# Will this change to a Trainium2 kernel pass its check?

The kernel runs 3 model parts in a row (qformer, siglip, santa) on the 8 cores of one Trainium2 chip. It is written with Tile and Bass and kept as a source tree under src/, which a build step joins into one file. The check builds it, runs it in the instruction-level simulator with the race detector on, and compares the outputs with a reference. The source before the change passes.

## The change

~~~diff
--- a/src/santa/layer.py
+++ b/src/santa/layer.py
@@ -12,18 +12,18 @@
     return gate
 def columns(kit, plan, wires, pack, received):
     with section(kit, "santa_project") as s:
-        turned = attention.turn_keys(s, plan, (2, 3, 4, 5), (0, 1, 6, 7))
+        joined = project.join(s, plan, 6)
+        project.start(s, plan)
+        turned = attention.turn_keys(s, plan, (0, 1, 2), (0, 1, 7))
         keys = attention.keep_keys(s, plan, turned, "act")
-        joined = project.join(s, plan, 4)
-        pace(s, 6, 3)
-        project.start(s, plan)
+        pace(s, 5, 3)
         arrived = project.arrive(s, plan, pack, received)
         s.wait("pe", joined)
         sent = project.project(s, plan, arrived)
         s.keep([sent], plan.sent)
-        s.banks(keys, 0, 1, 6, 7)
+        s.banks(keys, 0, 1, 7)
         s.banks([sent], 2, 3)
-        s.banks([joined], 4)
+        s.banks([joined], 6)
         s.rest(received, plan.hT, plan.w, plan.b, plan.k, plan.kT, pack.cols)
         s.rest(kit.consts.eye, kit.consts.ones)
     wires.post("qkv", [scatter(plan.received[:, :, :], plan.sent[:, :], "R (S b) n -> S b R n")])
@@ -32,16 +32,18 @@
     with section(kit, "santa_attention") as s:
         s.gate(delay=LEAVE)
         attention.start_scores(s, plan)
-        pace(s, 5, 0)
+        turned = attention.turn_keys(s, plan, (3, 4, 5), (0, 1, 7))
+        keys = attention.keep_keys(s, plan, turned, "act")
+        pace(s, 3, 2)
         *ready, values = attention.spread(s, plan)
         warm(s, 2, 0)
-        scored = attention.scores(s, plan, ready)
+        scored = attention.scores(s, plan, [*ready, *keys])
         exps, last, mixed = attention.attend(s, plan, scored, values)
         s.keep([mixed], plan.mix)
-        s.banks([mixed], 0, 3, 4)
+        s.banks([mixed], 0, 1, 3, 4)
         s.banks([exps[1]], 5, 6)
         s.banks([last], 7)
-        s.rest(plan.received, plan.q, plan.k_row, plan.kT, plan.v, plan.p, plan.pT, plan.own, plan.far)
+        s.rest(plan.received, plan.q, plan.k, plan.k_row, plan.kT, plan.v, plan.p, plan.pT, plan.own, plan.far)
         s.rest(*plan.soft.tensors, kit.consts.eye)
     wires.post("mix", [gather(plan.all_mix[:, :, :], plan.mix[:, :], ROWS)])
 def finish(kit, plan, wires, x):
--- a/src/santa/loads.py
+++ b/src/santa/loads.py
@@ -2,13 +2,14 @@
 from src.santa import config as c
 def source(kit, plan):
     ins = kit.ins
+    tiles = [ins["santa_" + name].rearrange("(k p) n -> k (p n)", p=128) for name in ("w_k", "w_v")]
+    spots = [plan.w_kv[i * c.TILES : (i + 1) * c.TILES, :] for i in range(2)]
+    yield "w_kv of santa", plan.w_kv, [*zip(spots, tiles)]
+    yield "w_q of santa", plan.w, [(plan.w[:, :, 0 : c.COLS], ins["santa_w_q"].rearrange("(k p) n -> p k n", p=128))]
     k, v = (ins[f"santa_{name}_past"][:, 0, :, :] for name in "kv")
     yield "k of santa", plan.k, [(plan.k[:, :, :, :], k.rearrange("(m i) (p j) e -> (i p) m j e", i=2, j=5))]
     pairs, rest = v[:, 0:256, :].rearrange("b (p j) e -> p b j e", j=2), v[:, 256:320, :].rearrange("b s e -> s b e")
     yield "v of santa", plan.v, [(plan.v[:, :, 0:2, :], pairs), (plan.v[0:64, :, 2, :], rest)]
-    tiles = [ins["santa_" + name].rearrange("(k p) n -> k (p n)", p=128) for name in ("w_k", "w_v")]
-    yield "w_kv of santa", plan.w_kv, [(plan.w_kv[:, i, :], tile) for i, tile in enumerate(tiles)]
-    yield "w_q of santa", plan.w, [(plan.w[:, :, 0 : c.COLS], ins["santa_w_q"].rearrange("(k p) n -> p k n", p=128))]
     yield by_rows("w_o of santa", plan.w_o, ins["santa_w_o"])
 def late_vectors(kit, pack):
     for name in ("g_a", "b_a"):
--- a/src/santa/plan.py
+++ b/src/santa/plan.py
@@ -7,9 +7,9 @@
         lay = kit.line_up
         for name, tensor in {
             **lay("a4", {"t_w": bf(128, c.TILES, c.COLS + 2 * c.THIN)}),
-            **lay("a2", {"w_kv": bf(c.TILES, 2, 128 * c.THIN)}),
             **lay("a3", {"t_k": bf(128, 6, 5, 128), "t_v": bf(128, c.BLOCK, 3, 128)}),
-            **lay("act", {"t_kT": bf(128, c.BLOCK, c.KEYS), "t_w_o": bf(128, c.TILES, c.COLS)}),
+            **lay("act", {"t_kT": bf(128, c.BLOCK, c.KEYS), "t_w_o": bf(128, c.TILES, c.COLS),
+                          "w_kv": bf(2 * c.TILES, 128 * c.THIN)}),
             **lay("kv", {"t_hT": bf(128, c.TILES, c.ROWS), "t_q": bf(128, c.BLOCK, 32), "k_row": bf(c.BLOCK, 128)}),
             **lay("row", {"t_p": bf(128, 2, c.KEYS), "t_pT": bf(128, 3, c.BLOCK * c.HEADS)}),
             **lay("row", {"far": bf(2, 6, c.KEYS)}, at=7168),
--- a/src/santa/project.py
+++ b/src/santa/project.py
@@ -4,11 +4,11 @@
     out, n = s.kit.f32(2)[: c.ROWS, : c.COLS + 2 * c.THIN], c.ROWS
     s.op("pe", (), s.kit.pe.matmul, out, s.kit.consts.ones[:, :n], plan.b[:, :], start=True, stop=False)
 def turn_kv(s, plan, bank):
-    spots = s.kit.bf16(bank)[:, : 2 * c.THIN * c.TILES].rearrange("p (i n k) -> p i n k", i=2, n=c.THIN)
-    return flips(s, [(spots[:, i, n, :], plan.w_kv[:, i, n :: c.THIN]) for i in range(2) for n in range(c.THIN)])
+    spots = s.kit.bf16(bank)[:, : 2 * c.THIN * c.TILES].rearrange("p (n i) -> p n i", n=c.THIN)
+    return flips(s, [(spots[:, n, :], plan.w_kv[:, n :: c.THIN]) for n in range(c.THIN)])
 def join(s, plan, bank):
-    turned = s.kit.bf16(bank)[:, : 2 * c.THIN * c.TILES].rearrange("p (n k) -> p k n", k=c.TILES)
-    return copy(s, "dve", plan.w[:, :, c.COLS :], turned)
+    turned = s.kit.bf16(bank)[:, : 2 * c.THIN * c.TILES].rearrange("p (n i k) -> p k i n", i=2, k=c.TILES)
+    return copy(s, "dve", plan.w[:, :, c.COLS :].rearrange("p k (i n) -> p k i n", i=2), turned)
 def arrive(s, plan, pack, received):
     grouped = received[:, 0:6, :].rearrange("p R (k r) -> p k R r", k=c.ONCE_TILES)
     marks = []
--- a/src/siglip/layer.py
+++ b/src/siglip/layer.py
@@ -1,7 +1,6 @@
 from src.common.exchange import gather, scatter
 from src.common.matmul import pace, preload, touch
 from src.common.order import LEAVE, section
-from src.santa import attention as keys_ahead
 from src.santa import config as after
 from src.santa import project
 from src.siglip import attention, close, fold, mlp
@@ -27,7 +26,7 @@
     wires.post("mix3", [scatter(plan.all_a[:, :, :], plan.mix_a[:, :, :], "R p S n -> S p R n"), thin])
 def feed_forward(kit, plan, wires, stream, all_y0):
     rows, sums, banks = (5, 6, 7), (3, 4, 2), (6, 7, 0, 1, 5)
-    stream.batch("v of santa", kit.lines.opened + 1)
+    stream.batch("w_q of santa", kit.lines.opened + 1)
     with section(kit, "siglip_feed_forward") as s:
         s.gate(delay=LEAVE)
         preload(s, kit.ACT.Gelu_apprx_tanh)
@@ -56,29 +55,26 @@
         s.rest(kit.consts.eye, kit.consts.power, kit.consts.eye4, kit.consts.ones, kit.consts.ones4, kit.consts.zeros)
     wires.post("parts3", [scatter(plan.parts[:, :], plan.part[:, :], "R (S r) n -> S (R r) n")])
 def hand_over(kit, plan, wires, stream, next_plan, gate):
-    stream.batch("w_q of santa", gate)
+    stream.batch("k of santa", gate)
     with section(kit, "siglip_fold") as s:
         preload(s, kit.ACT.Exp)
-        turned = keys_ahead.turn_keys(s, next_plan, (0, 1), (6, 7))
-        pace(s, 6, 0)
+        weights = project.turn_kv(s, next_plan, 6)
+        pace(s, 8, 0)
         summed, rows = fold.rows(s, plan, (3, 4, 2))
         s.keep(summed[2:], plan.parts)
-        pace(s, 2, 1)
-        s.wait("pe", *rows)
-        weights = project.turn_kv(s, next_plan, 4)
-        pace(s, 2, 1)
-        keys = keys_ahead.keep_keys(s, next_plan, turned, "act")
+        pace(s, 10, 1)
         done = fold.hand_over(s, plan, 5, after.EPS, rows)
         s.keep([done], plan.xn3T)
         s.keep(rows, plan.y1)
-        s.banks(rows, 3, 2)
-        s.banks([*rows, weights], 4)
+        s.banks(rows, 3, 2, 4)
+        s.banks([weights], 6)
         s.banks([done], 5)
-        s.banks(keys, 6, 7)
-        s.rest(plan.y1, plan.wide, next_plan.k, next_plan.kT, next_plan.w_kv, *plan.stats.tensors[:4])
+        s.rest(plan.y1, plan.wide, next_plan.w_kv, *plan.stats.tensors[:4])
         s.rest(kit.consts.fold, kit.consts.eye, kit.consts.power)
     wires.post("xn3", [gather(plan.all_xn3T[:, :, :], plan.xn3T[:, :], "R p n -> S p R n")])
+    stream.batch("v of santa", kit.lines.opened + 1)
     with section(kit, "siglip_widen") as s:
+        s.gate(delay=LEAVE)
         s.keep([fold.widen(s, plan)], plan.y1_wide, plan.y1)
     wires.post("cols3", [scatter(plan.x2_cols[:, :], plan.y1_wide[:, :], "R r (S n) -> S (R r) n")])
 def rows_out(kit, plan, wires):
~~~

## Review

The diff moves w_kv from line a2 to line act in src/santa/plan.py and gives it 2 * c.TILES partitions. The question for this read of that file: which tensors share the lines act, a2, a3 and a4?

~~~text
$ cat -n src/santa/plan.py | sed -n '1,60p'
1	from src.common.arena import BF16, F32
2	from src.common.softmax import Soft
3	from src.santa import config as c
4	class Plan:
5	    def __init__(self, kit, vec_at):
6	        bf = lambda *shape: (list(shape), BF16)
7	        lay = kit.line_up
8	        for name, tensor in {
9	            **lay("a4", {"t_w": bf(128, c.TILES, c.COLS + 2 * c.THIN)}),
10	            **lay("a2", {"w_kv": bf(c.TILES, 2, 128 * c.THIN)}),
11	            **lay("a3", {"t_k": bf(128, 6, 5, 128), "t_v": bf(128, c.BLOCK, 3, 128)}),
12	            **lay("act", {"t_kT": bf(128, c.BLOCK, c.KEYS), "t_w_o": bf(128, c.TILES, c.COLS)}),
13	            **lay("kv", {"t_hT": bf(128, c.TILES, c.ROWS), "t_q": bf(128, c.BLOCK, 32), "k_row": bf(c.BLOCK, 128)}),
14	            **lay("row", {"t_p": bf(128, 2, c.KEYS), "t_pT": bf(128, 3, c.BLOCK * c.HEADS)}),
15	            **lay("row", {"far": bf(2, 6, c.KEYS)}, at=7168),
16	            **lay(
17	                "wire",
18	                {
19	                    "t_sent": bf(c.ROWS, c.COLS + 2 * c.THIN),
20	                    "received": bf(c.BLOCK, 8, c.COLS + 2 * c.THIN),
21	                    "t_mix": bf(128, c.HEADS * c.BLOCK),
22	                    "t_all_mix": bf(128, 8, c.HEADS * c.BLOCK),
23	                    "t_y2": bf(c.ROWS, c.COLS),
24	                },
25	                at=22080,
26	            ),
27	            **lay("out", {"t_all_y2": bf(c.ROWS, 8, c.COLS)}),
28	        }.items():
29	            setattr(self, name.removeprefix("t_"), tensor)
30	        rows = {"t_b": bf(1, c.COLS + 2 * c.THIN), "t_b_o": bf(1, c.COLS)}
31	        rows |= {"own": bf(2, 32), "own32": ([2, 32], F32)}
32	        self.b, self.b_o, self.own, self.own32 = lay("vec", rows, vec_at).values()
33	        self.soft = Soft(kit, "sa", "vec", vec_at + 2048, 128, 2)
34	    def posts(self, before):
35	        return {
36	            "y1": [before.all_y1[:, :, :, :]],
37	            "qkv": [self.received[:, :, :]],
38	            "mix": [self.all_mix[:, :, :]],
39	            "y2": [self.all_y2[:, :, :]],
40	        }
41	def constants(s, plan):
42	    pool = s.kit.pool
43	    own = plan.own32[:, :].rearrange("p (j g) -> p j g", j=2)
44	    blank = s.op("pool", (), pool.memset, own, 0.0)
45	    select = {"out": own, "in_": own, "compare_op": s.kit.ALU.not_equal, "fill": 1.0, "base": 0}
46	    made = s.op("pool", [blank], pool.affine_select, **select, pattern=[[-1, 2], [0, 16]], channel_multiplier=1)
47	    done = s.op("pool", [made], pool.tensor_copy, plan.own[:, :], plan.own32[:, :])
48	    s.keep([done], plan.own, plan.own32)
49	def distances(s, plan):
50	    pool, new = s.kit.pool, plan.far[:, :, c.PAST :]
51	    s.op("pool", (), pool.memset, plan.far[:, :, : c.PAST], 0.0)
52	    blank = s.op("pool", (), pool.memset, new, c.FAR)
53	    select = {"out": new, "in_": new, "compare_op": s.kit.ALU.not_equal, "fill": 0.0, "base": 0}
54	    select |= {"pattern": [[2, 6], [-1, c.BLOCK]], "channel_multiplier": 1}
55	    s.keep([s.op("pool", [blank], pool.affine_select, **select)], plan.far)
~~~

In src/santa/plan.py w_kv would stand on line act at line 12 after t_kT and t_w_o, and line_up, bound to lay at line 7, does the placing; the import at line 1 points to src/common/arena.py. The question for this grep over src: where is line_up defined?

~~~text
$ grep -rnE 'line_up|lay\(|"(act|a2|a3|a4|a1)"|bank_tiles|def banks|def rest|def keep\b|def gate|LEAVE =|def batch|\.batch\(|def pace|def flips|def spread|def turn_keys' src
src/schedule.py:38:        stream.batch("w_ck", flight=5)
src/schedule.py:77:            small(s, line, "act", loads)
src/common/norm.py:10:        self.tensors = list(kit.line_up(zone, {f"{name}_{k}": f32(n) for k, n in sizes}, at).values())
src/common/norm.py:35:    if engine == "act":
src/common/norm.py:36:        return s.op("act", after, kit.act.activation, out, in_, ACT.Identity, bias=stats.nm, scale=stats.rs)
src/common/kit.py:15:        self.place, self.line_up = self.arena.place, self.arena.line_up
src/common/arena.py:6:    "act": 21760,
src/common/arena.py:8:    "a1": 22528,
src/common/arena.py:9:    "a2": 26880,
src/common/arena.py:10:    "a3": 18432,
src/common/arena.py:11:    "a4": 9216,
src/common/arena.py:40:    def line_up(self, zone, items, at=0):
src/common/stream.py:5:    def batch(self, until, gate=None, flight=RING):
src/common/order.py:2:ENGINES = ("pe", "act", "dve", "pool")
src/common/order.py:4:LEAVE = 2400
src/common/order.py:17:        self.engines = {"pe": kit.pe, "act": kit.act, "dve": kit.dve, "pool": kit.pool, "sp": kit.sp}
src/common/order.py:32:    def gate(self, *marks, delay=0):
src/common/order.py:38:    def keep(self, marks, *tensors):
src/common/order.py:45:    def rest(self, *tensors):
src/common/order.py:47:    def banks(self, marks, *numbers):
src/common/consts.py:7:        at = kit.line_up(
src/common/matmul.py:12:def flips(s, moves, after=(), base=0):
src/common/matmul.py:26:    if engine == "act":
src/common/matmul.py:27:        return s.op("act", after, s.kit.act.activation, out, in_, ACT.Identity, bias=col)
src/common/matmul.py:34:    mark = s.op("act", after, s.kit.act.activation, consts.spill[:, :], consts.zeros[:, 0:1], func)
src/common/matmul.py:50:def pace(s, rounds, bank):
src/common/matmul.py:64:    if engine == "act":
src/common/matmul.py:65:        return s.op("act", after, s.kit.act.activation, out, in_, ACT.Identity, bias=bias, scale=gain)
src/common/matmul.py:68:    if scale is not None and engine != "act":
src/common/matmul.py:70:    if engine == "act":
src/common/matmul.py:71:        return s.op("act", after, s.kit.act.activation, out, in_, ACT.Copy, scale=1.0 if scale is None else scale)
src/common/softmax.py:8:        placed = kit.line_up(zone, {f"{name}_{k}": ([rows, n], F32) for k in ("nb", "sm", "rc")}, at)
src/common/softmax.py:19:    return s.op("act", after, call, p, scores, ACT.Exp, bias=soft.nb[rows, cols], scale=scale, accum_out=soft.sm[rows, cols])
src/qformer/selfattn.py:31:    k_a_out = add_col(s, "act", plan.k_a[:, :], k_a, plan.cols_self[:, 2:3], [k_a_done])
src/qformer/selfattn.py:32:    k_b_out = add_col(s, "act", plan.k_b[:, :], k_b, plan.cols_self[LOW, 3:4], [k_b_done])
src/qformer/selfattn.py:54:    v_out = copy(s, "act", plan.v[:, 1, :], v_1[0], [v_1[1]])
src/qformer/selfattn.py:58:    banks, engines, turned = (4, 0, 5), ("dve", "dve", "act"), []
src/qformer/selfattn.py:85:        add_col(s, "act", out[:, 128:192], second, bias[:, 1:2], [marks[2]]),
src/qformer/cross.py:28:def spread(s, plan, h, exp):
src/qformer/layer.py:14:        for engine in ("act", "dve"):
(120 lines in all)
~~~

The grep put line_up at src/common/arena.py line 40 and the numbers act 21760 in line 6, a1 22528, a2 26880, a3 18432 and a4 9216; the other placements were cut at 40 lines. The questions for this read: are those numbers sizes or offsets, and does line_up check a zone's bound?

~~~text
$ cat -n src/common/arena.py | sed -n '1,60p'
1	from concourse import mybir
2	BF16, F32 = mybir.dt.bfloat16, mybir.dt.float32
3	ZONES = {
4	    "const": 5120,
5	    "vec": 26624,
6	    "act": 21760,
7	    "a0": 22528,
8	    "a1": 22528,
9	    "a2": 26880,
10	    "a3": 18432,
11	    "a4": 9216,
12	    "kv": 7168,
13	    "row": 11264,
14	    "wire": 33792,
15	    "out": 4096,
16	}
17	BANKS = ((0, 1), (2,), (3,), (4, 5), (6, 7))
18	class Arena:
19	    def __init__(self, nc, slab):
20	        self.nc, self.base, self.at = nc, slab, {}
21	        offset = 0
22	        for name, size in ZONES.items():
23	            self.at[name] = (offset, size)
24	            offset += size
25	        self.size = offset
26	        self.banks = {}
27	        for group in BANKS:
28	            name = "bank" + "".join(map(str, group))
29	            self.banks |= dict.fromkeys(group, nc.alloc_psum_tensor(name, [128, 512 * len(group)], F32))
30	    @staticmethod
31	    def total():
32	        return sum(ZONES.values())
33	    def place(self, name, zone, at, shape, dtype=BF16):
34	        start, size = self.at[zone]
35	        need = mybir.dt.size(dtype)
36	        for n in shape[1:]:
37	            need *= n
38	        assert at % 32 == 0 and at + need <= size, (name, zone, at, need, size)
39	        return self.nc.alloc_sbuf_tensor_at(name, list(shape), dtype, offset=self.base + start + at)
40	    def line_up(self, zone, items, at=0):
41	        placed = {}
42	        for name, (shape, dtype) in items.items():
43	            placed[name] = self.place(name, zone, at, shape, dtype)
44	            need = mybir.dt.size(dtype)
45	            for n in shape[1:]:
46	                need *= n
47	            at += (need + 31) // 32 * 32
48	        return placed
49	    def f32(self, bank):
50	        first = next(group[0] for group in BANKS if bank in group)
51	        return self.banks[bank][:, (bank - first) * 512 : (bank - first + 1) * 512]
52	    def bf16(self, bank):
53	        return self.f32(bank).bitcast(BF16)
54	    def wide(self, bank):
55	        assert any(len(group) == 2 and group[0] == bank for group in BANKS)
56	        return self.banks[bank][:, :]
~~~

The numbers of src/common/arena.py are zone sizes; offsets accumulate from line 21, line 38 asserts at + need <= size, and place hands out a fixed SBUF offset, so tensors of one zone can share bytes. From the w_kv hunk, the question: which placements lie on zone act, and what is the value of TILES?

~~~text
$ grep -rnE '^(BLOCK|KEYS|TILES|COLS|THIN|PAST|ONCE_TILES|HEADS|ROWS|[A-Z_, ]+)\b.* = .*[0-9]|(lay|line_up|place|small|Soft|Stats|put)\(.*"act", *(\{|[0-9a-z])|^ +"act",$' src
src/schedule.py:65:    at = [load[0] for load in loads].index(name) + 1
src/schedule.py:75:        read = s.op("dve", (), kit.dve.memset, three.own32[:, ds(kit.half["dve"], 1)], 0.0)
src/schedule.py:77:            small(s, line, "act", loads)
src/schedule.py:81:        blank = s.op("pool", [built], kit.pool.memset, three.all_y2[:, :, :], 0.0)
src/common/norm.py:8:        f32 = lambda n: ([rows, n], F32)
src/common/norm.py:9:        sizes = (("st", 6 * chunks), ("mv", 2), ("ve", 1), ("rs", 1), ("nm", 1))
src/common/norm.py:10:        self.tensors = list(kit.line_up(zone, {f"{name}_{k}": f32(n) for k, n in sizes}, at).values())
src/common/norm.py:26:    kit, rows = s.kit, stats.rs.shape[0]
src/common/norm.py:28:    seen = s.op("dve", [seen], kit.dve.tensor_scalar, stats.ve, stats.mv[:, 1:2], eps, None, ALU.add)
src/common/norm.py:41:    tiles, done = n // 128, normalize(s, "dve", stats, normed, part, [root])
src/common/norm.py:42:    turned = s.kit.bf16(bank)[:, : tiles * rows]
src/common/norm.py:43:    moves = [(turned[:, t * rows : (t + 1) * rows], normed[:, columns(t)]) for t in range(tiles)]
src/common/kit.py:16:        self.f32, self.bf16, self.wide = self.arena.f32, self.arena.bf16, self.arena.wide
src/common/kit.py:20:        self.half[engine] = getattr(self, engine).partition_id() % 2
src/common/mesh.py:3:CORES = 8
src/common/arena.py:17:BANKS = ((0, 1), (2,), (3,), (4, 5), (6, 7))
src/common/arena.py:21:        offset = 0
src/common/arena.py:50:        first = next(group[0] for group in BANKS if bank in group)
src/common/stream.py:4:        self.kit, self.todo, self.turn = kit, list(loads), 0
src/common/stream.py:12:                name, tensor, parts = self.todo.pop(0)
src/common/stream.py:33:        mark = s.mark(line, s.engines[queue].dma_start(dst, src), 16)
src/common/stream.py:38:    tiles = tensor[:, :, :].rearrange("p (c j) n -> p c j n", j=3)
src/common/stream.py:39:    rows = src.rearrange("(c p j) n -> p c j n", p=128, j=3)
src/common/stream.py:44:    rows, n = tensor.shape[0], src.shape[0]
src/common/stream.py:45:    src = src.unsqueeze(0)
src/common/order.py:3:RING = 8
src/common/order.py:4:LEAVE = 2400
src/common/order.py:5:VECTORS = 3
src/common/order.py:10:        self.gate, self.opened = tc.alloc_semaphore("gate"), 0
src/common/order.py:20:        self.count[line] = self.count.get(line, 0) + by
src/common/rows.py:2:CHUNK = 384
src/common/rows.py:9:        mark = chain(s, region(s.kit, bank), [(ones[:, :128], bias[:, at])], stop=False)
src/common/consts.py:6:        square, row = ([128, 128], BF16), ([1, 512], BF16)
src/common/consts.py:24:        self.read_only = (self.eye, self.eye4, self.ones, self.ones4, self.fold, self.power, self.zeros)
src/common/consts.py:26:        self.quarter = (self.ones4, self.eye4)
src/common/consts.py:29:        zeros = s.op("dve", (), dve.memset, self.zeros[:, :], 0.0)
src/common/consts.py:32:        rows = s.op("dve", (), dve.memset, self.power[:, :], -0.5)
src/common/consts.py:38:        pool, dve, eye32, fold32 = kit.pool, kit.dve, self.eye32[:, :], self.fold32[:, :]
src/common/consts.py:39:        zero = s.op("pool", (), pool.memset, eye32, 0.0)
src/common/consts.py:44:        eye = s.op("dve", [diagonal], dve.tensor_copy, self.eye[:, :], eye32)
(371 lines in all)
~~~

The act placements and the value of TILES were not shown, since the pattern met too many lines. src/schedule.py line 81 memsets three.all_y2 on pool and line 65 indexes loads by name. The question for this read, from the reordered loads: in which order do batches and layers run?

~~~text
$ cat -n src/schedule.py | sed -n '24,96p'
24	from src.siglip.loads import source as siglip_source
25	from src.siglip.plan import Plan as SiglipPlan
26	def run(tc, ins, outs):
27	    with tc.nc.sbuf_tensor("slab", [128, Arena.total()], mybir.dt.uint8), tc.manual_schedule():
28	        kit = Kit(tc, ins, outs, tc.nc.sbuf_base - Arena.total())
29	        kit.consts = Consts(kit)
30	        one = QformerPlan(kit)
31	        two = SiglipPlan(kit, one.end)
32	        three = SantaPlan(kit, two.end)
33	        loads = [*qformer_source(kit, one), *siglip_source(kit, two), *santa_source(kit, three)]
34	        vectors = [*qformer_vectors(kit, one, two.pack), *siglip_vectors(kit, two), *santa_vectors(kit, two.pack)]
35	        stream = Stream(kit, between(loads, vectors, "w_co"))
36	        wires = Exchange(kit, one.posts())
37	        start(kit, one, two, three)
38	        stream.batch("w_ck", flight=5)
39	        qformer.self_attention(kit, one, wires)
40	        qformer.source_rows(kit, one, stream)
41	        qformer.first_close(kit, one, wires, stream)
42	        qformer.cross_start(kit, one, wires, stream)
43	        qformer.cross_attention(kit, one, wires)
44	        plain([*siglip_rows(kit, two), *santa_rows(kit, three)], kit)
45	        qformer.feed_forward(kit, one, wires, stream, two.pack)
46	        qformer.hand_over(kit, one, wires, stream)
47	        wires.close()
48	        wires = Exchange(kit, two.posts(one))
49	        qformer.rows_out(kit, one, wires)
50	        siglip.attend(kit, two, wires, one.all_xn0T)
51	        qformer.output(kit, one, wires)
52	        siglip.feed_forward(kit, two, wires, stream, one.all_y0)
53	        gate = santa.prepare(kit, three)
54	        siglip.hand_over(kit, two, wires, stream, three, gate)
55	        wires.close()
56	        wires = Exchange(kit, three.posts(two))
57	        santa.columns(kit, three, wires, two.pack, two.all_xn3T)
58	        siglip.rows_out(kit, two, wires)
59	        santa.attend(kit, three, wires, stream)
60	        siglip.output(kit, two, wires)
61	        santa.finish(kit, three, wires, two.x2_cols)
62	        wires.close()
63	        santa.output(kit, three)
64	def between(loads, vectors, name):
65	    at = [load[0] for load in loads].index(name) + 1
66	    return [*loads[:at], ("vec2", None, vectors), *loads[at:]]
67	def plain(loads, kit):
68	    assert len(loads) == 6
69	    for _, dst, src in loads:
70	        kit.sp.dma_start(dst, src)
71	def start(kit, one, two, three):
72	    with section(kit, "start") as s:
73	        zeros = kit.consts.fill(s)
74	        kit.read_half("dve")
75	        read = s.op("dve", (), kit.dve.memset, three.own32[:, ds(kit.half["dve"], 1)], 0.0)
76	        for line, loads in zip(("vec0", "vec1"), early_vectors(kit, one)):
77	            small(s, line, "act", loads)
78	        built = kit.consts.build(s)
79	        preload(s, kit.ACT.Exp, [zeros])
80	        two.pack.clear(s)
81	        blank = s.op("pool", [built], kit.pool.memset, three.all_y2[:, :, :], 0.0)
82	        s.keep([blank], three.all_y2)
83	        s.wait("pool", read)
84	        santa_constants(s, three)
85	    kit.fixed = {id(t) for t in kit.consts.read_only}
~~~

The diff's stream.batch calls in src/siglip/layer.py take new load names, and the grep put batch at src/common/stream.py line 5. The questions for this read: on which queue does each load start, and what does the gate argument make the queue wait for?

~~~text
$ cat -n src/common/stream.py | sed -n '1,52p'
1	from src.common.order import RING, section
2	class Stream:
3	    def __init__(self, kit, loads):
4	        self.kit, self.todo, self.turn = kit, list(loads), 0
5	    def batch(self, until, gate=None, flight=RING):
6	        kit, started = self.kit, []
7	        with section(kit, "stream") as s:
8	            if gate is not None:
9	                kit.sp.wait_ge(kit.lines.gate, gate)
10	            name, vectors = None, {}
11	            while name != until:
12	                name, tensor, parts = self.todo.pop(0)
13	                if name.startswith("vec"):
14	                    vectors.setdefault(name, []).extend(t for t, _, _ in parts)
15	                    for _, dst, src in parts:
16	                        s.mark(name, kit.sp.dma_start(dst, src), 16)
17	                    continue
18	                marks = []
19	                for dst, src in parts:
20	                    line = f"load{self.turn % RING}"
21	                    self.turn += 1
22	                    if len(started) >= flight:
23	                        s.wait("sp", started[-flight])
24	                    started.append(s.mark(line, kit.sp.dma_start(dst, src), 16))
25	                    marks.append(started[-1])
26	                s.keep(marks, tensor)
27	            for line, tensors in vectors.items():
28	                s.keep([(line, s.count[line])], *unique(tensors))
29	def unique(tensors):
30	    return {id(tensor): tensor for tensor in tensors}.values()
31	def small(s, line, queue, loads):
32	    for _, dst, src in loads:
33	        mark = s.mark(line, s.engines[queue].dma_start(dst, src), 16)
34	    s.keep([mark], *unique(tensor for tensor, _, _ in loads))
35	def by_rows(name, tensor, src):
36	    return name, tensor, [(tensor[:, :, :], src.rearrange("(k p) n -> p k n", p=128))]
37	def by_threes(name, tensor, src, pieces=slice(None)):
38	    tiles = tensor[:, :, :].rearrange("p (c j) n -> p c j n", j=3)
39	    rows = src.rearrange("(c p j) n -> p c j n", p=128, j=3)
40	    return name, tensor, [(tiles[:, pieces, :, :], rows[:, pieces, :, :])]
41	def by_blocks(name, tensor, src):
42	    return name, tensor, [(tensor[:, :, :], src.rearrange("(p k) n -> p k n", p=128))]
43	def row(tensor, src, at=0):
44	    rows, n = tensor.shape[0], src.shape[0]
45	    src = src.unsqueeze(0)
46	    return tensor, tensor[:, at : at + n], src if rows == 1 else src.to_broadcast([rows, n])
~~~

src/schedule.py lines 52-60 show siglip.feed_forward, santa.prepare, siglip.hand_over, santa.columns, siglip.rows_out, santa.attend; stream.py lines 8-26 start loads on sp after one gate wait when a gate is given, in list order. The open hazards are the act and a4 bytes under earlier tenants, banks 6, 0, 1 and 4, and the gates. The question: what do siglip's sections release, and when?

~~~text
$ cat -n src/siglip/layer.py | sed -n '8,87p'
8	from src.siglip import config as c
9	def attend(kit, plan, wires, received):
10	    with section(kit, "siglip_attention") as s:
11	        pace(s, 11, 0)
12	        arrived = attention.arrive(s, plan, received)
13	        q_out, k_out, v_done, scored = attention.project(s, plan, arrived)
14	        turned, exps, mixed = attention.attend(s, plan, scored, v_done)
15	        evacuated, copied = attention.send_copies(s, plan, mixed)
16	        s.keep(copied, plan.mix_a, plan.mix_b)
17	        for n, bank in enumerate((1, 2, 5, 6)):
18	            s.banks([turned[n]], bank)
19	        s.banks([evacuated[0]], 4)
20	        s.banks([evacuated[1]], 3)
21	        s.banks([exps[3]], 7, 0)
22	        s.keep(arrived[-2:], received)
23	        s.rest(plan.hT, plan.w_q, plan.w_k, plan.w_v, plan.q, plan.k, plan.v, plan.p, plan.pT)
24	        s.rest(plan.pack.cols, *plan.soft.tensors)
25	        s.rest(kit.consts.eye)
26	    thin = scatter(plan.all_b[:, :], plan.mix_b[:, :, :], "R i S n -> S (R i) n")
27	    wires.post("mix3", [scatter(plan.all_a[:, :, :], plan.mix_a[:, :, :], "R p S n -> S p R n"), thin])
28	def feed_forward(kit, plan, wires, stream, all_y0):
29	    rows, sums, banks = (5, 6, 7), (3, 4, 2), (6, 7, 0, 1, 5)
30	    stream.batch("v of santa", kit.lines.opened + 1)
31	    with section(kit, "siglip_feed_forward") as s:
32	        s.gate(delay=LEAVE)
33	        preload(s, kit.ACT.Gelu_apprx_tanh)
34	        picked = close.pick(s, plan, all_y0)
35	        close.residual(s, plan, rows, picked, lambda: pace(s, 2, 0))
36	        mlp.start(s, plan, sums)
37	        touch(s, 0, plan.w_thin[:, 0:384])
38	        pace(s, 4, 0)
39	        close.first(s, plan, 0)
40	        projected = close.project(s, plan, rows)
41	        kept, normed = close.norm(s, plan, rows, (0, 1, 7), projected, lambda: pace(s, 7, 1))
42	        hid = [mlp.up(s, plan, 0, banks[0], each=normed), mlp.up(s, plan, 1, banks[1])]
43	        mlp.residual(s, plan, sums, kept)
44	        for m in range(2, c.HIDDEN_TILES):
45	            hid.append(mlp.up(s, plan, m, banks[m % 5], [hid[m - 5]] if m >= 5 else ()))
46	            mlp.down(s, plan, m - 2, sums, hid[m - 2])
47	        for m in (c.HIDDEN_TILES - 2, c.HIDDEN_TILES - 1):
48	            summed = mlp.down(s, plan, m, sums, hid[m])
49	        out = mlp.finish(s, plan, sums, summed)
50	        s.keep(out, plan.part)
51	        for mark, bank in zip(out, sums):
52	            s.banks([mark], bank)
53	        s.banks([hid[-1]], *banks)
54	        s.rest(plan.x1, plan.xn, plan.hmT, plan.hid, plan.all_a, plan.all_b, plan.w_o, plan.w_thin, plan.w_up)
55	        s.rest(plan.w_down_a, plan.w_down_b, all_y0, plan.x, plan.b_o, plan.b_down, plan.pack.cols, *plan.stats.tensors)
56	        s.rest(kit.consts.eye, kit.consts.power, kit.consts.eye4, kit.consts.ones, kit.consts.ones4, kit.consts.zeros)
57	    wires.post("parts3", [scatter(plan.parts[:, :], plan.part[:, :], "R (S r) n -> S (R r) n")])
58	def hand_over(kit, plan, wires, stream, next_plan, gate):
59	    stream.batch("w_q of santa", gate)
60	    with section(kit, "siglip_fold") as s:
61	        preload(s, kit.ACT.Exp)
62	        turned = keys_ahead.turn_keys(s, next_plan, (0, 1), (6, 7))
63	        pace(s, 6, 0)
64	        summed, rows = fold.rows(s, plan, (3, 4, 2))
65	        s.keep(summed[2:], plan.parts)
66	        pace(s, 2, 1)
67	        s.wait("pe", *rows)
68	        weights = project.turn_kv(s, next_plan, 4)
69	        pace(s, 2, 1)
70	        keys = keys_ahead.keep_keys(s, next_plan, turned, "act")
71	        done = fold.hand_over(s, plan, 5, after.EPS, rows)
72	        s.keep([done], plan.xn3T)
73	        s.keep(rows, plan.y1)
74	        s.banks(rows, 3, 2)
75	        s.banks([*rows, weights], 4)
76	        s.banks([done], 5)
77	        s.banks(keys, 6, 7)
78	        s.rest(plan.y1, plan.wide, next_plan.k, next_plan.kT, next_plan.w_kv, *plan.stats.tensors[:4])
79	        s.rest(kit.consts.fold, kit.consts.eye, kit.consts.power)
80	    wires.post("xn3", [gather(plan.all_xn3T[:, :, :], plan.xn3T[:, :], "R p n -> S p R n")])
81	    with section(kit, "siglip_widen") as s:
82	        s.keep([fold.widen(s, plan)], plan.y1_wide, plan.y1)
83	    wires.post("cols3", [scatter(plan.x2_cols[:, :], plan.y1_wide[:, :], "R r (S n) -> S (R r) n")])
84	def rows_out(kit, plan, wires):
85	    halves = slice(0, 16), slice(16, 32)
86	    wires.to_first("y1", lambda rank: [(plan.all_y1[t, rank, :, :], plan.y1[halves[t], :]) for t in range(2)])
87	def output(kit, plan, wires):
~~~

The question for this read, from the hunks of src/santa/layer.py: which section does prepare open to return its gate, which tensors does it release, and when does attend load w_o?

~~~text
$ cat -n src/santa/layer.py | sed -n '1,80p'
1	from src.common.exchange import gather, scatter
2	from src.common.matmul import pace, touch, warm
3	from src.common.order import LEAVE, section
4	from src.santa import attention, close, project
5	from src.santa.plan import distances
6	ROWS = "R p n -> S p R n"
7	def prepare(kit, plan):
8	    with section(kit, "santa_prepare") as s:
9	        gate = s.gate(delay=LEAVE)
10	        s.keep([s.op("pool", (), kit.pool.memset, plan.q[:, :, :], 0.0)], plan.q)
11	        distances(s, plan)
12	    return gate
13	def columns(kit, plan, wires, pack, received):
14	    with section(kit, "santa_project") as s:
15	        turned = attention.turn_keys(s, plan, (2, 3, 4, 5), (0, 1, 6, 7))
16	        keys = attention.keep_keys(s, plan, turned, "act")
17	        joined = project.join(s, plan, 4)
18	        pace(s, 6, 3)
19	        project.start(s, plan)
20	        arrived = project.arrive(s, plan, pack, received)
21	        s.wait("pe", joined)
22	        sent = project.project(s, plan, arrived)
23	        s.keep([sent], plan.sent)
24	        s.banks(keys, 0, 1, 6, 7)
25	        s.banks([sent], 2, 3)
26	        s.banks([joined], 4)
27	        s.rest(received, plan.hT, plan.w, plan.b, plan.k, plan.kT, pack.cols)
28	        s.rest(kit.consts.eye, kit.consts.ones)
29	    wires.post("qkv", [scatter(plan.received[:, :, :], plan.sent[:, :], "R (S b) n -> S b R n")])
30	def attend(kit, plan, wires, stream):
31	    stream.batch("w_o of santa", kit.lines.opened + 1)
32	    with section(kit, "santa_attention") as s:
33	        s.gate(delay=LEAVE)
34	        attention.start_scores(s, plan)
35	        pace(s, 5, 0)
36	        *ready, values = attention.spread(s, plan)
37	        warm(s, 2, 0)
38	        scored = attention.scores(s, plan, ready)
39	        exps, last, mixed = attention.attend(s, plan, scored, values)
40	        s.keep([mixed], plan.mix)
41	        s.banks([mixed], 0, 3, 4)
42	        s.banks([exps[1]], 5, 6)
43	        s.banks([last], 7)
44	        s.rest(plan.received, plan.q, plan.k_row, plan.kT, plan.v, plan.p, plan.pT, plan.own, plan.far)
45	        s.rest(*plan.soft.tensors, kit.consts.eye)
46	    wires.post("mix", [gather(plan.all_mix[:, :, :], plan.mix[:, :], ROWS)])
47	def finish(kit, plan, wires, x):
48	    with section(kit, "santa_close") as s:
49	        warm(s, 2, 2)
50	        close.residual(s, plan, x)
51	        touch(s, 2, plan.w_o[:, 15, :])
52	        pace(s, 8, 2)
53	        done = close.project(s, plan)
54	        s.keep([done], plan.y2)
55	        s.banks([done], 1, 2)
56	        s.rest(x, plan.all_mix, plan.w_o, plan.b_o, kit.consts.eye, kit.consts.ones)
57	    wires.to_first("y2", lambda rank: [(plan.all_y2[:, rank, :], plan.y2[:, :])])
58	def output(kit, plan):
59	    kit.sp.dma_start(kit.outs[2][:, :].rearrange("p (R n) -> p R n", R=8), plan.all_y2[:, :, :])
~~~

siglip/layer.py line 54 releases hid, hmT and the others only at the end of siglip_feed_forward, and santa_prepare, which opens its gate without waiting for a mark, stands after it in program order; santa line 31 loads w_o at its own gate. The question for this grep: which siglip tensors lie on act and a4?

~~~text
$ grep -rnE '^(BLOCK|KEYS|TILES|COLS|THIN|PAST|HIDDEN|WIDE|X|ROWS|HIDDEN_TILES|SEQ|DIM|[A-Z][A-Z_0-9]*(, [A-Z][A-Z_0-9]*)*) += |lay\(|place\(|zone|"[a-z_0-9A-Z]+": (bf|f32|\()|bf\(' src/siglip
src/siglip/config.py:1:DIM = 1152
src/siglip/config.py:2:TILES = DIM // 128
src/siglip/config.py:3:ONCE = 768
src/siglip/config.py:4:HALF = 128
src/siglip/config.py:5:POSITIONS = 256
src/siglip/config.py:6:HEAD = 72
src/siglip/config.py:7:HEADS = 2
src/siglip/config.py:8:COLS = HEAD * HEADS
src/siglip/config.py:9:THIN = COLS - 128
src/siglip/config.py:10:HIDDEN = 1076
src/siglip/config.py:11:HIDDEN_TILES = 9
src/siglip/config.py:12:SCALE = 0.11785113
src/siglip/config.py:13:EPS = 1e-6
src/siglip/config.py:14:ONCE_TILES = ONCE // 128
src/siglip/config.py:15:PACKED = {
src/siglip/config.py:23:WIDE = dict.fromkeys(("g_a", "b_a", "g_m", "b_m"), 3)
src/siglip/config.py:24:EARLY_UP = 2
src/siglip/config.py:25:EARLY_DOWN = 5
src/siglip/close.py:6:CHUNKS = rows.cuts(3)
src/siglip/plan.py:11:            **lay("a4", {f"w_{n}": bf(128, c.TILES, c.COLS) for n in "qkv"}),
src/siglip/plan.py:12:            **lay("a2", {"s_w_o": bf(128, 8, c.DIM), "w_thin": bf(128, c.DIM)}),
src/siglip/plan.py:13:            **lay("a1", {"s_w_up": bf(128, c.TILES, c.HIDDEN)}),
src/siglip/plan.py:14:            **lay("a0", {"w_down_a": bf(128, c.EARLY_DOWN, c.DIM), "w_down_b": bf(128, c.HIDDEN_TILES - c.EARLY_DOWN, c.DIM)}),
src/siglip/plan.py:15:            **lay(
src/siglip/plan.py:18:                    "hT": bf(128, c.TILES, c.POSITIONS),
src/siglip/plan.py:19:                    "s_q": bf(c.HEAD, c.HEADS, c.POSITIONS),
src/siglip/plan.py:20:                    "s_k": bf(c.HEAD, c.HEADS, c.POSITIONS),
src/siglip/plan.py:21:                    "s_v": bf(128, 2, 3 * c.HEAD),
src/siglip/plan.py:22:                    "s_p": bf(128, 4, c.POSITIONS),
src/siglip/plan.py:23:                    "s_pT": bf(128, c.HEADS, 2, c.POSITIONS),
src/siglip/plan.py:26:            **lay("kv", {"s_xn": bf(128, c.DIM), "hmT": bf(128, c.TILES, c.HALF), "s_hid": bf(128, c.HIDDEN_TILES, c.HALF)}),
src/siglip/plan.py:27:            **lay("row", {"x": bf(128, c.ONCE), "x1": bf(128, c.DIM), "wide": bf(16, c.DIM)}),
src/siglip/plan.py:28:            **lay("wire", {"s_mix_a": bf(128, 8, c.HALF), "s_mix_b": bf(c.THIN, 8, c.HALF), "s_all_a": bf(128, 8, c.HALF),
src/siglip/plan.py:29:                           "s_all_b": bf(128, c.HALF), "s_part": bf(128, c.DIM), "s_parts": bf(128, c.DIM)}, at=22080),
src/siglip/plan.py:30:            **lay("wire", {"xn3T": bf(128, 16 * c.TILES), "all_xn3T": bf(128, 8, 16 * c.TILES), "x2_cols": bf(128, 256),
src/siglip/plan.py:31:                           "y1_wide": bf(16, 2048), "y1": bf(32, c.DIM)}),
src/siglip/plan.py:37:        vectors = {"s_b_o": bf(1, c.DIM), "s_b_down": bf(1, c.DIM)}
src/siglip/plan.py:38:        self.b_o, self.b_down = lay("vec", vectors, at).values()
src/siglip/fold.py:5:TWICE = 896
src/siglip/attention.py:4:DIMS = slice(0, c.HEAD)
(41 lines in all)
~~~

The hazards turn on what gate, keep, rest and banks do, and the first grep put them at src/common/order.py lines 32 to 47. The question for this read: does the semaphore count of a section's gate match a section opened later?

~~~text
$ cat -n src/common/order.py | sed -n '1,75p'
1	from contextlib import contextmanager
2	ENGINES = ("pe", "act", "dve", "pool")
3	RING = 8
4	LEAVE = 2400
5	VECTORS = 3
6	class Lines:
7	    def __init__(self, tc):
8	        names = [*ENGINES, *(f"load{k}" for k in range(RING)), *(f"vec{k}" for k in range(VECTORS))]
9	        self.semaphores = {name: tc.alloc_semaphore(name) for name in names}
10	        self.gate, self.opened = tc.alloc_semaphore("gate"), 0
11	def whole(tensor):
12	    return tensor[tuple(slice(None) for _ in tensor.shape)]
13	class Section:
14	    def __init__(self, kit, lines, done):
15	        self.kit, self.lines, self.done = kit, lines, done
16	        self.count, self.reached, self.first, self.fixed = {}, {}, None, {}
17	        self.engines = {"pe": kit.pe, "act": kit.act, "dve": kit.dve, "pool": kit.pool, "sp": kit.sp}
18	    def mark(self, line, ins, by=1):
19	        ins.then_inc(self.lines[line], by)
20	        self.count[line] = self.count.get(line, 0) + by
21	        self.first = self.first or (line, self.count[line])
22	        return line, self.count[line]
23	    def wait(self, engine, *marks):
24	        for mark in marks:
25	            line, n = mark
26	            if self.reached.get((engine, line), 0) < n:
27	                self.engines[engine].wait_ge(self.lines[line], n)
28	                self.reached[engine, line] = n
29	    def op(self, engine, after, call, *args, **kwargs):
30	        self.wait(engine, *after)
31	        return self.mark(engine, call(*args, **kwargs))
32	    def gate(self, *marks, delay=0):
33	        self.wait("pool", *marks)
34	        lines = self.kit.lines
35	        self.kit.pool.nop(**({"cycle_cnt": delay} if delay else {})).then_inc(lines.gate, 1)
36	        lines.opened += 1
37	        return lines.opened
38	    def keep(self, marks, *tensors):
39	        for t in tensors:
40	            if id(t) in self.kit.fixed:
41	                self.fixed[id(t)] = t
42	        for line, n in marks:
43	            more = [whole(t) for t in tensors if id(t) not in self.fixed]
44	            self.done.setdefault((self.lines[line], n), []).extend(more)
45	    def rest(self, *tensors):
46	        self.keep([*self.count.items()], *tensors)
47	    def banks(self, marks, *numbers):
48	        self.keep(marks, *(self.kit.arena.banks[k] for k in numbers))
49	@contextmanager
50	def section(kit, name):
51	    done = {}
52	    with kit.tc.tile_critical(name=name, done=done):
53	        s = Section(kit, kit.lines.semaphores, done)
54	        yield s
55	        s.rest()
56	        if s.fixed:
57	            line, n = s.first
58	            done.setdefault((s.lines[line], n), []).extend(whole(t) for t in s.fixed.values())
~~~

The santa_attention hunk puts turn_keys on banks 0, 1 and 7 between start_scores and spread, and this file is named by the import in src/santa/layer.py line 4. The question for this read: which banks do start_scores, spread, scores and attend write and read?

~~~text
$ cat -n src/santa/attention.py | sed -n '1,80p'
1	from src.common.matmul import chain, copy, flips, warm
2	from src.common.softmax import expo, inverse, peak, share
3	from src.santa import config as c
4	LAST = slice(0, c.KEYS - 256)
5	NEW = slice(64, 64 + c.BLOCK)
6	def turn_keys(s, plan, pairs, banks):
7	    turned = []
8	    for m, number in zip(pairs, banks):
9	        bank = s.kit.bf16(number)[:, : 5 * 128]
10	        done = flips(s, [(bank[:, j * 128 : (j + 1) * 128], plan.k[:, m, j, :]) for j in range(5)])
11	        turned.append((m, bank.rearrange("p (j i n) -> p i n j", j=5, i=2), done))
12	    return turned
13	def keep_keys(s, plan, turned, engine):
14	    marks = []
15	    for m, bank, done in turned:
16	        for i in range(2):
17	            out = plan.kT[:, 2 * m + i, : c.PAST].rearrange("p (n j) -> p n j", j=5)
18	            mark = copy(s, engine, out, bank[:, i, :, :], [done])
19	        marks.append(mark)
20	    return marks
21	def spread(s, plan):
22	    kit, thin = s.kit, c.THIN
23	    part = lambda at: plan.received[:, :, c.COLS + at : c.COLS + at + thin]
24	    row = copy(s, "act", plan.k_row[:, :].rearrange("p (R n) -> p R n", R=8), part(0))
25	    values = part(thin).unsqueeze(1).to_broadcast([c.BLOCK, c.BLOCK, 8, thin])
26	    v_out = copy(s, "act", plan.v[NEW, :, 2, :].rearrange("p b (R n) -> p b R n", R=8), values)
27	    heads = kit.bf16(3)[:, : c.HEADS * c.BLOCK]
28	    own = [plan.received[:, g // 2, g % 2 * 128 : g % 2 * 128 + 128] for g in range(c.HEADS)]
29	    flipped = flips(s, [(heads[:, g * c.BLOCK : (g + 1) * c.BLOCK], query) for g, query in enumerate(own)])
30	    turned = kit.bf16(4)[:, : c.BLOCK]
31	    key = flips(s, [(turned, plan.k_row[:, :])], [row])
32	    by_pair = heads.rearrange("p (g m i) -> p i m g", g=c.HEADS, i=2)
33	    for i in range(2):
34	        q_out = copy(s, "dve", plan.q[:, i::2, 16 * i : 16 * i + 16], by_pair[:, i, :, :], [flipped], scale=c.SCALE)
35	    k_out = copy(s, "dve", plan.kT[:, :, c.PAST :], turned.unsqueeze(1).to_broadcast([128, c.BLOCK, c.BLOCK]), [key])
36	    return q_out, k_out, v_out
37	def regions(kit):
38	    return [kit.f32((5, 6)[m // 4])[m % 4 * 32 : m % 4 * 32 + 32, : c.KEYS] for m in range(6)]
39	def start_scores(s, plan):
40	    for m, out in enumerate(regions(s.kit)):
41	        chain(s, out, [(plan.own[:, :], plan.far[:, m, :])], stop=False)
42	def scores(s, plan, spread_marks):
43	    kit, marks = s.kit, []
44	    s.wait("pe", *spread_marks)
45	    for m, out in enumerate(regions(kit)):
46	        marks.append(chain(s, out, [(plan.q[:, b, :], plan.kT[:, b, :]) for b in (2 * m, 2 * m + 1)], start=False))
47	    return marks[3], marks[5]
48	def attend(s, plan, scored, values):
49	    kit, soft = s.kit, plan.soft
50	    turned = kit.bf16(7)[:, : 3 * 192].rearrange("p (j n) -> p j n", j=3)
51	    parts = ((0, slice(0, 128)), (1, slice(0, 64)))
52	    at = [kit.f32((5, 6)[n])[rows, : c.KEYS] for n, rows in parts]
53	    warm(s, 3, 0)
54	    tops = [peak(s, soft, slice(n, n + 1), at[n], [scored[n]], rows) for n, rows in parts]
55	    exps = [expo(s, soft, n, plan.p[rows, n, :], at[n], [tops[n]], rows=rows) for n, rows in parts]
56	    for n, rows in parts:
57	        p = plan.p[rows, n, :]
58	        done = inverse(s, soft, slice(n, n + 1), [exps[n]], rows)
59	        shared = share(s, "dve", soft, n, p, [done], rows)
60	        cols = slice(128 * n, 128 * n + rows.stop)
61	        moves = [(turned[:, j, cols], p[:, j:256:2]) for j in range(2)]
62	        flipped = flips(s, [*moves, (turned[LAST, 2, cols], p[:, 256 : c.KEYS])], [shared])
63	    warm(s, 2, 0)
64	    first = copy(s, "dve", plan.pT[:, 0:2, :], turned[:, 0:2, :], [flipped])
65	    last = copy(s, "dve", plan.pT[LAST, 2, :], turned[LAST, 2, :])
66	    out = kit.f32(0)[:, : 12 * 16]
67	    s.wait("pe", last, values)
68	    for b in range(c.BLOCK):
69	        cols = slice(16 * b, 16 * b + 16)
70	        for j, rows in ((0, slice(0, 128)), (1, slice(0, 128)), (2, LAST)):
71	            ins = kit.pe.matmul(out[:, cols], plan.v[rows, b, j, :], plan.pT[rows, j, cols], start=j == 0, stop=j == 2)
72	    mixed = s.mark("pe", ins)
73	    return exps, last, copy(s, "dve", plan.mix[:, :], out, [mixed])
~~~

src/santa/attention.py lines 37-38 and 44 put scores in banks 5 and 6 and wait pe on the passed marks, so banks 0, 1 and 7 are freed by then. siglip/layer.py line 55 leaves all_y0 live past the first batch. The question: on which zone is all_y0, what else is on act, and what are the santa sizes?

~~~text
$ grep -rnE '(lay|line_up)\("(act|out)"|^ +"(a[0-4]|act|kv|row|wire|out|vec)",$|"[a-z_0-9]*all_y[01]": |^(KEYS|THIN|BLOCK|COLS|TILES|PAST) = |pe\.transpose|def hand_over\(|wait\("(pe|dve)", \*' src
src/common/matmul.py:5:    s.wait("pe", *after)
src/common/matmul.py:13:    s.wait("pe", *after)
src/common/matmul.py:16:        ins = s.kit.pe.transpose(out, in_, s.kit.consts.eye[rows, rows])
src/qformer/selfattn.py:77:    s.wait("pe", *after)
src/qformer/cross.py:20:    s.wait("pe", *after)
src/qformer/config.py:2:TILES = DIM // 128
src/qformer/config.py:7:COLS = HEAD * HEADS
src/qformer/layer.py:32:KEYS = range(0, 3), range(3, 11)
src/qformer/layer.py:140:        s.wait("pe", *columns)
src/qformer/layer.py:159:def hand_over(kit, plan, wires, stream):
src/qformer/plan.py:10:            "act",
src/qformer/plan.py:30:        wide = list(lay("act", wide, at=3 * c.DIM * 2).values())
src/qformer/plan.py:36:            "a2",
src/qformer/plan.py:49:            "row",
src/qformer/plan.py:61:        self.rows, self.wide = lay("act", {"rows0": ([32, c.DIM], F32), "wide0": bf(32, c.DIM)}, at=12288).values()
src/qformer/plan.py:67:            "wire",
src/qformer/plan.py:78:                "all_y0": bf(128, 2, c.DIM),
src/qformer/fold.py:19:def hand_over(s, plan, bank, eps, columns, rows):
src/santa/config.py:2:TILES = DIM // 128
src/santa/config.py:5:BLOCK = ROWS // 8
src/santa/config.py:9:COLS = OWN * HEAD
src/santa/config.py:10:THIN = 16
src/santa/config.py:11:PAST = 320
src/santa/config.py:12:KEYS = PAST + BLOCK
src/santa/plan.py:12:            **lay("act", {"t_kT": bf(128, c.BLOCK, c.KEYS), "t_w_o": bf(128, c.TILES, c.COLS)}),
src/santa/plan.py:17:                "wire",
src/santa/plan.py:27:            **lay("out", {"t_all_y2": bf(c.ROWS, 8, c.COLS)}),
src/santa/attention.py:44:    s.wait("pe", *spread_marks)
src/siglip/config.py:2:TILES = DIM // 128
src/siglip/config.py:8:COLS = HEAD * HEADS
src/siglip/config.py:9:THIN = COLS - 128
src/siglip/layer.py:58:def hand_over(kit, plan, wires, stream, next_plan, gate):
src/siglip/layer.py:67:        s.wait("pe", *rows)
src/siglip/plan.py:16:                "act",
src/siglip/fold.py:12:def hand_over(s, plan, bank, eps, rows):
~~~

The last grep put all_y0 below the wire header of src/qformer/plan.py, not on act, and showed rows0 on act at 12288 and wide0 after it (line 61). It gave santa's THIN 16, PAST 320, and formulas without DIM or ROWS. Two points stay open: wide0 against w_kv, and the body of fold.hand_over. The question for the check: does the changed kernel pass?

## Verdict

1. The change moves w_kv to zone act with 2 * TILES partitions, loads w_kv and w_q first, moves three key turns into santa_attention, and gates v on siglip_widen.
2. Memory: PAST 320, THIN 16, and likely BLOCK 12, TILES 16, COLS 256. kT takes 12*332*2 = 7968 bytes, w_o 16*256*2 = 8192, w_kv 128*16*2 = 4096; the end 20256 is within 21760 (arena.py lines 6, 38). kT, w_o and w_kv are disjoint.
3. Earlier tenants: siglip's act tensors and a4 weights are released in siglip_attention (siglip/layer.py line 23). The qformer's wide0 on act likely overlaps w_kv's first bytes; its last reader was not read. This risk weighs most. Tile likely orders the load after that reader; it stays open.
4. Banks: turn_kv uses bank 6, apart from the rows in 3, 4, 2, so the removed pe wait is not needed for that bank. fold.hand_over still gets rows; its body was not read, so that is open, likely safe.
5. Keys: by the end of the wait in scores, pe has waited for the act marks of the later turns, before attend turns its shares into bank 7 and puts its output in bank 0 (attention.py lines 44, 50, 66).
6. Gates: pool increments in program order, and opened + 1 names the next one. The section after the v batch is siglip_widen itself, so sp likely does not block it.
7. Layout: turn_kv writes n, i, k; join reads k, i, n. These agree.
The kernel likely passes.

Forecast: passes.

## The check

~~~text
tile_stack_qformer_siglip_santa.py: 40 modules, 1878 lines
Relative error of output 0 in the simulator: 4.840e-03
Relative error of output 1 in the simulator: 5.902e-03
Relative error of output 2 in the simulator: 6.665e-03
1 passed
~~~

## What the pass rests on

The check passed with the changed kernel, errors at most 6.665e-03. w_kv is now loaded in the batch before siglip_feed_forward, while that section reads w_o from zone a2 (siglip/plan.py line 12), w_kv's old zone. From that, the question: what does tile_critical wait for on entry?

~~~text
$ grep -rnE 'tile_critical|done:|done=|_critical' lib/concourse/tile.py
(library or docs, not printed)
~~~

Whether siglip's w_o is already loaded by the batch before siglip_feed_forward decides which tensor's bytes would be lost on a2. The question: where in the loads and batch names does w_o of siglip stand, and which section reads plan.w_o?

~~~text
$ grep -rnE 'stream\.batch\(|"w_[a-z_]+ of siglip|yield .*siglip|by_(rows|threes|blocks)\(|plan\.w_o' src
src/schedule.py:38:        stream.batch("w_ck", flight=5)
src/common/stream.py:35:def by_rows(name, tensor, src):
src/common/stream.py:37:def by_threes(name, tensor, src, pieces=slice(None)):
src/common/stream.py:41:def by_blocks(name, tensor, src):
src/qformer/layer.py:36:        touched = touch(s, 3, plan.w_o[:, 5, 0:384])
src/qformer/layer.py:48:        s.rest(plan.mem, plan.memT, plan.w_ck, plan.w_o, kit.consts.zeros)
src/qformer/layer.py:49:    stream.batch("w_cq", gate)
src/qformer/layer.py:53:    stream.batch("vec2", kit.lines.opened + 1)
src/qformer/layer.py:57:        projected = close.project(s, plan, FIRST, plan.mixT, plan.w_o, picked)
src/qformer/layer.py:74:        s.rest(plan.mixT, plan.xn, plan.w_o, plan.w_ck, plan.w_cv, plan.w_2, plan.memT)
src/qformer/layer.py:113:    stream.batch("w_up", gate)
src/qformer/layer.py:127:    stream.batch("w_v of siglip", kit.lines.opened + 1)
src/qformer/layer.py:161:    stream.batch("w_o a of siglip", kit.lines.opened + 1)
src/qformer/layer.py:177:    stream.batch("w_up a of siglip", gate)
src/qformer/loads.py:12:    yield "w_o", plan.w_o, mix_rows(plan.w_o, ins["qformer_w_o"])
src/santa/layer.py:31:    stream.batch("w_o of santa", kit.lines.opened + 1)
src/santa/layer.py:53:        touch(s, 2, plan.w_o[:, 15, :])
src/santa/layer.py:58:        s.rest(x, plan.all_mix, plan.w_o, plan.b_o, kit.consts.eye, kit.consts.ones)
src/santa/close.py:11:    done = chain(s, out, [(mix[:, g, :], plan.w_o[:, g, :]) for g in range(c.HEADS)], start=False)
src/santa/loads.py:13:    yield by_rows("w_o of santa", plan.w_o, ins["santa_w_o"])
src/siglip/layer.py:29:    stream.batch("w_q of santa", kit.lines.opened + 1)
src/siglip/layer.py:53:        s.rest(plan.x1, plan.xn, plan.hmT, plan.hid, plan.all_a, plan.all_b, plan.w_o, plan.w_thin, plan.w_up)
src/siglip/layer.py:58:    stream.batch("k of santa", gate)
src/siglip/layer.py:75:    stream.batch("v of santa", kit.lines.opened + 1)
src/siglip/close.py:18:        pairs = [(plan.all_a[:, t, :], plan.w_o[:, t, at]) for t in range(8)] + [(plan.all_b[:, :], plan.w_thin[:, at])]
src/siglip/loads.py:6:        yield by_threes(f"{name} of siglip", getattr(plan, name), ins["siglip_" + name])
src/siglip/loads.py:7:    yield "w_o a of siglip", plan.w_o, mix_rows(plan.w_o, ins["siglip_w_o"], 0, 4)
src/siglip/loads.py:8:    yield "w_o b of siglip", plan.w_o, mix_rows(plan.w_o, ins["siglip_w_o"], 4, 8)
src/siglip/loads.py:9:    yield "w_o c of siglip", plan.w_thin, thin_rows(kit, plan)
src/siglip/loads.py:10:    yield by_threes("w_up a of siglip", plan.w_up, ins["siglip_w_up"], slice(0, c.EARLY_UP))
src/siglip/loads.py:11:    yield by_threes("w_up b of siglip", plan.w_up, ins["siglip_w_up"], slice(c.EARLY_UP, 3))
src/siglip/loads.py:15:    yield "w_down a of siglip", plan.w_down_a, [(plan.w_down_a[:, :, :], tiles[:, :n, :])]
src/siglip/loads.py:16:    yield "w_down b of siglip", plan.w_down_b, [(plan.w_down_b[:, : c.HIDDEN_TILES - 1 - n, :], tiles[:, n:, :]), last]
src/siglip/loads.py:26:        yield pack.load(name, ins["siglip_" + name].rearrange("(h d) -> h d", h=c.HEADS))
src/siglip/loads.py:27:    yield from pack.load_flat("b_v", ins["siglip_b_v"])
src/siglip/loads.py:29:        yield pack.load_wide(name, ins["siglip_" + name])
src/siglip/loads.py:30:    yield from pack.load_flat("b_up of siglip", ins["siglip_b_up"])
src/siglip/loads.py:33:        yield row(getattr(plan, name), kit.ins["siglip_" + name])
~~~

The last grep showed w_o b and c of siglip before w_up a, the batch of src/qformer/layer.py line 177, so the loads of w_o on a2 come before the batch at siglip/layer.py line 29; siglip/close.py line 18 reads it later. tile.py lines did not show entry waits. The question: which file defines tile_critical?

~~~text
$ grep -rnE tile_critical docs
(library or docs, not printed)
~~~

The grep found no defining file but pointed to docs/trainium-docs/programming-models/02-tile.md lines 118 to 140, on critical sections and done. The question for this read: which engines wait at a section's start?

~~~text
$ cat -n docs/trainium-docs/programming-models/02-tile.md | sed -n '114,165p'
(library or docs, not printed)
~~~

siglip/plan.py line 12 puts w_o at offset 0 of a2. The question: with w_kv put back on a2, does siglip_feed_forward find its w_o overwritten?

The early load of w_kv, in the batch ahead of siglip_feed_forward, is safe because w_kv lies on zone act and not on its old zone a2. On a2 its 128*16*2 = 4096 bytes at offset 0 cover the first bytes of siglip's w_o on 32 partitions. The load comes after w_o's own loads and before close.py line 18 reads w_o. The matmul should then read w_kv's bytes.

~~~diff
--- a/src/santa/plan.py
+++ b/src/santa/plan.py
@@ -9,7 +9,8 @@
             **lay("a4", {"t_w": bf(128, c.TILES, c.COLS + 2 * c.THIN)}),
             **lay("a3", {"t_k": bf(128, 6, 5, 128), "t_v": bf(128, c.BLOCK, 3, 128)}),
             **lay("act", {"t_kT": bf(128, c.BLOCK, c.KEYS), "t_w_o": bf(128, c.TILES, c.COLS),
-                          "w_kv": bf(2 * c.TILES, 128 * c.THIN)}),
+                          }),
+            **lay("a2", {"w_kv": bf(2 * c.TILES, 128 * c.THIN)}),
             **lay("kv", {"t_hT": bf(128, c.TILES, c.ROWS), "t_q": bf(128, c.BLOCK, 32), "k_row": bf(c.BLOCK, 128)}),
             **lay("row", {"t_p": bf(128, 2, c.KEYS), "t_pT": bf(128, 3, c.BLOCK * c.HEADS)}),
             **lay("row", {"far": bf(2, 6, c.KEYS)}, at=7168),
~~~

The build should pass. The run should stop with a bad read: the matmul over w_o at src/siglip/close.py line 18 should find bytes last written through w_kv, likely reported as potentially conflicting; likely no race and no deadlock.

~~~text
tile_stack_qformer_siglip_santa.py: 40 modules, 1879 lines
E   concourse.bass_interp.WorkerFailure: Worker process crashed during simulation: 6 (exit code 1), 8 (exit code 1)
E   Worker 6 raised RuntimeError: Attempt to read data for sbuf tensor timed_kernel/s_w_o_188 (id: 99) accessed memory that's potentially conflicting with
E     - timed_kernel/w_kv_234 (debug: Some(OpDebugInfo(OpDebugInfoData { op_name: None, tensorizer_id: None, filename: Some("tile_stack_qformer_siglip_santa.py"), lineno: Some(61), bass_funcname: Some("common_arena__Arena.place"), kernel_name: Some("test_tile_stack_qformer_siglip_santa:timed_kernel"), 
E    [len(self.mem_ids) = 164]
E   caused by RuntimeError: in instruction I-1998: OpDebugInfo(OpDebugInfoData { op_name: None, tensorizer_id: None, filename: Some("tile_stack_qformer_siglip_santa.py"), lineno: Some(277), bass_funcname: Some("common_matmul__chain"), kernel_name: Some("test_tile_stack_qformer_siglip_santa:timed_kernel"), 
E   (The other workers' errors are in this exception's `raised`, and on stderr.)
1 failed
~~~

## Why

In src/santa/plan.py the change moves w_kv from zone a2 to zone act, while src/siglip/layer.py loads it in the batch ahead of siglip_feed_forward. On a2 that load lands on the first bytes of siglip's w_o before the matmul at src/siglip/close.py line 18 reads them. The changed kernel passed; with w_kv alone put back on a2, worker 6 stopped in a chain instruction, on a read of s_w_o potentially conflicting with w_kv. The runs do not isolate the new banks, the moved key turns, the later gate of v, or w_kv's load against wide0 on act.

Here w_kv on a2 held in its old shape when loaded in the batch after siglip_feed_forward, as in the source before the change, and failed in its new shape when loaded in the batch before it, while on act it held with that earlier load.

Read before the verdict: src/santa/plan.py:1-60, src/common/arena.py:1-60, src/schedule.py:24-96, src/common/stream.py:1-52, src/siglip/layer.py:8-87, src/santa/layer.py:1-80, src/common/order.py:1-75, src/santa/attention.py:1-80.
